# Will this change to a Trainium2 kernel pass its check?

The kernel runs 3 model parts in a row (jina, sd15, granite350) on the 8 cores of one Trainium2 chip. It is written with Tile and Bass and kept as a source tree under src/, which a build step joins into one file. The check builds it, runs it in the instruction-level simulator with the race detector on, and compares the outputs with a reference. The source before the change passes.

## The change

~~~diff
--- a/src/granite/ffn.py
+++ b/src/granite/ffn.py
@@ -46,8 +46,9 @@
                                               in1=a.ap.rearrange("p (m t) -> p m t", m=2), op=ALU.mult))
     mm.free = a.free = (tick,)
     return tick
-def down(k, hidden):
+def down(k, hidden, after):
     nc, g = k.nc, k.g
+    k.dve.wait(*after)
     acc = k.acc.take(k.pe)
     k.pe.wait(g.in_["down"], *hidden)
     done = [k.pe.mark(product(k, acc.ap[:N, b, :], [(g.ghid[:, m, :], g.gwdown[:, m, lo:hi]) for m in range(FM)])) for b, (lo, hi) in enumerate(HALVES)]
--- a/src/granite/plan.py
+++ b/src/granite/plan.py
@@ -10,11 +10,11 @@
     ("gact", "gxn", [N, X], BF), ("gact", "gxT", [128, 5, N], BF), ("gcache", "gt1", [N, 5, 2, 32], F32), ("gcache", "gt2", [N, 5, 2, 32], F32),
     ("gact", "gqd", [N, 5, 2, E], BF), ("gact", "gvn", [N, E], BF), ("gact", "gvx", [128, 2, 128], BF), ("gact", "gst", [128, 2, 8], F32),
     ("gact", "gp", [128, 2, S + 2], BF), ("gact", "gpT", [128, 2, 2, 128], BF), ("gact", "gdn", [128, 2, 128], BF), ("gact", "gmix", [128, 2, N], BF),
-    ("gout", "gwo", [128, KT, D], BF), ("gout", "gg_m", [N, D], BF), ("gffn", "gwgate", [128, KT, 128 * FM], BF), ("gffn", "gwup", [128, KT, 128 * FM], BF),
-    ("gffn", "ghn", [N, D], BF), ("gffn", "gwdown", [128, FM, D], BF), ("gffn", None, 4096, None),
-    ("gffn", "gx2", [N, D], F32),
-    ("gffn", "gh2T", [128, KT, N], BF), ("gffn", "gpart", [N, D], BF),
-    ("gact", "gact", [128, 2, 128], F32), ("gact", "ghid", [128, FM, N], BF), ("gffn", "gy", [16, D], BF),
+    ("gout", "gwo", [128, KT, D], BF), ("gout", "gg_m", [N, D], BF),
+    ("gact", "gact", [128, 2, 128], F32), ("gact", "ghid", [128, FM, N], BF),
+    ("gffn", "gwgate", [128, KT, 128 * FM], BF), ("gffn", "gwup", [128, KT, 128 * FM], BF), ("gffn", "ghn", [N, D], BF),
+    ("gffn", "gwdown", [128, FM, D], BF), ("gffn", None, 8704, None), ("gffn", "gx2", [N, D], F32), ("gffn", None, 512, None),
+    ("gffn", "gpart", [N, D], BF), ("gffn", "gy", [16, D], BF), ("gffn", None, 512, None), ("gffn", "gh2T", [128, KT, N], BF),
 )
 def rings(k):
     g = k.g
--- a/src/jina/qkv.py
+++ b/src/jina/qkv.py
@@ -34,9 +34,9 @@
         j.k_in = k.act.mark(k.nc.scalar.activation(out=j.jkT[:m, c, OWN * half : OWN * half + OWN], in_=slot.ap[:m, :OWN], func=ACTF.Identity,
                                                    bias=column(k, "jina_b_k", c, m)))
         slot.free = (j.k_in,)
-def queries(k, lo, hi):
+def queries(k, lo, hi, which=MS):
     j = k.j
-    for c, at, m in MS:
+    for c, at, m in which:
         slot = k.mm.take(k.pe)
         k.pe.wait(j.w_in["q"], *j.xT_in[lo // 128 : hi // 128])
         done = k.pe.mark(product(k, slot.ap[:m, : hi - lo], [(j.jwq[:, i, at : at + m], j.jxT[:, i, lo:hi]) for i in range(KT)]))
--- a/src/schedule.py
+++ b/src/schedule.py
@@ -76,33 +76,33 @@
     return go
 def jina(k):
     j, s, port, f = k.j, k.s, k.port, hands(k)
-    steps(attend.first_tile(k, lambda: qkv.values(k, 5)), None, None, None, lambda: j.ahead(3), None, None, f("0:3"), None, None, f("0:3"))
-    qkv.queries(k, 128, 384)
+    steps(attend.first_tile(k, lambda: qkv.values(k, 5)), None, None, lambda: qkv.queries(k, 128, 384, qkv.MS[:1]), lambda: j.ahead(3),
+          None, lambda: qkv.queries(k, 128, 384, qkv.MS[1:]), None, None, f("0:3"))
     consts.turn_vectors(k, k.vectors)
     k.arena.use(k, "main")
     k.stream.hold(port["jm0"].here())
     loads.last(k)
     s.w_in = {}
     sloads.take(k, ("g_a", "b_a", "wk", "wq", "wv", "wo"))
-    f("4:10")()
+    f("4:8")()
     j.ga_in, j.ba_in = (consts.spread_row(k, getattr(j, f"j{n}"), j.w_in[n]) for n in ("g_a", "b_a"))
-    f("4:8")()
-    steps(proj.tile(k, 0), None, None, None, lambda: (k.nc.scalar.preload_act_table_set(GELU), f("4:4")()), None, f("0:3"))
+    f("4:4")()
+    j.ahead(2)
+    steps(proj.tile(k, 0), None, None, None, lambda: (k.nc.scalar.preload_act_table_set(GELU), f("0:10")()), None, f("0:3"))
     steps(ffn.up(k, (0,)))
     k.nc.scalar.preload_act_table_set(EXP)
-    f("1:0")()
-    j.ahead(3)
     steps(ffn.down(k, 0))
     j.gm_in, j.bm_in = (consts.spread_row(k, getattr(j, f"j{n}"), j.w_in[n]) for n in ("g_m", "b_m"))
     sloads.spread(k, "g_a", "b_a")
-    f("3:8 3:8 3:10")()
-    steps(finish.tiles(k, (0,), j.jy0), f("2:8"), None, None, f("0:8"))
-    steps(first.normed(k, j.y_in), f("0:10"))
+    f("4:6 6:6")()
+    j.ahead(1)
+    steps(finish.tiles(k, (0,), j.jy0), f("0:6"), None, None, f("0:6"))
+    steps(first.normed(k, j.y_in), f("0:8"))
     k.stream.hold(port["js0"].here())
     sloads.take(k, ("mem", "wck", "wcv"), (j.q_in, j.k_in, j.v_in))
     sloads.take(k, ("g_c", "b_c"))
     sloads.biases(k)
-    f("4:8 4:8 4:8 2:6")()
+    f("4:6 4:6 4:6")()
 def sd15(k):
     j, s, port, f = k.j, k.s, k.port, hands(k)
     turned = first.turned(k, port["sh"].here())
@@ -110,71 +110,72 @@
     k.stream.hold(port["sh"].here())
     sloads.take(k, ("wcq", "wco", "g_m", "b_m", "wgate"))
     sloads.spread(k, "g_c", "b_c")
-    f("0:5")()
+    f("0:4")()
     kT = sattend.keys(k, (*turned, s.w_in["wk"]))
     qT = sattend.queries(k, s.swq, (*turned, s.w_in["wq"]))
     v = sattend.values(k, (*turned, s.w_in["wv"]))
-    f("0:3")()
-    steps(sattend.attend(k, port["srm"], s.skT, lambda r: s.sv[:, r, :], 256, (kT, qT, v), s.smix, s.srm), f("0:18"))
+    f("0:2")()
+    steps(sattend.attend(k, port["srm"], s.skT, lambda r: s.sv[:, r, :], 256, (kT, qT, v), s.smix, s.srm), f("0:14"))
     send(k, port["y0"], ONE, finish.moves_rows(k, (0,), j.jy0), senders=8)
+    f("4:0")()
     sattend.memory(k)
     k.back.until(38)
     attended = last(k)
-    f("2:8 2:10")()
+    f("0:4")()
     k.stream.hold(port["srm"].here())
     gloads.cache(k, "k", attended + tuple(port[p].gone() for p in ("jm0", "jm1", "jm2")))
     sloads.take(k, ("wup", "wdown"))
     gloads.turns(k, attended)
     sloads.spread(k, "g_m", "b_m")
     steps(output.output(k, port["srm"], s.srm, s.swo, "sd15_b_o", s.sx, (s.sg_c, [s.gc_in]), (s.sb_c, [s.bc_in]), (port["sx"].here(), s.w_in["wo"], s.w_in["b_o"])),
-          f("0:10"), f("1:8 1:0"), f("0:3"))
+          f("0:10"), f("0:8"), f("0:3"))
     qT = sattend.queries(k, s.swcq, (*s.hT_in, s.w_in["wcq"]))
-    f("0:4")()
-    steps(sattend.attend(k, port["src"], s.skTm, lambda r: s.svm, 128, (qT, s.mem_in), s.smixc, s.src), f("0:12"), f("1:0"))
-    f("2:4")()
-    turn(k, attended, 0, 1, 2, 3)()
-    f("2:10")()
+    f("0:3")()
+    steps(sattend.attend(k, port["src"], s.skTm, lambda r: s.svm, 128, (qT, s.mem_in), s.smixc, s.src), f("0:12"))
+    f("2:0 4:8")()
     k.stream.hold(port["src"].here())
     steps(output.output(k, port["src"], s.src, s.swco, "sd15_b_co", s.sx2, (s.sg_m, [s.gm_in]), (s.sb_m, [s.bm_in]), (s.x2_in, s.w_in["wco"], s.w_in["b_co"])),
-          f("0:10"), lambda: (k.nc.scalar.preload_act_table_set(GELU), f("1:8 1:0")()), f("0:3"))
+          f("0:10"), lambda: (k.nc.scalar.preload_act_table_set(GELU), f("0:8")()), f("0:3"))
     crossed = last(k)
     steps(sffn.up(k))
-    turn(k, attended, 4, 5)()
     sffn.down(k)
     gloads.cache(k, "v", crossed)
-    f("1:0")()
+    f("3:0 4:4")()
     projected = last(k)
     gloads.projections(k, projected)
     keys.clear_queries(k, projected)
     keys.rotation(k)
-    f("3:4")()
     k.stream.hold(port["srs"].here())
     gloads.output(k, last(k))
     odd, rows = sffn.total(k, port["srs"].here())
     send(k, port["gx"], HALF, sffn.moves_odd(k), odd)
     send(k, port["y1"], ONE, sffn.moves_rows(k), rows, senders=8)
     keys.gain(k)
-    f("4:0")()
-    k.nc.scalar.preload_act_table_set(EXP)
-    turn(k, attended, 6, 7)()
-    over = last(k)
-    for n in ("gate", "up"):
-        gloads.ffn(k, n, over)
+    f("1:0")()
+    turn(k, attended, 0, 1, 2, 3, 4, 5)()
+    k.nc.scalar.preload_act_table_set(EXP)
 def granite(k):
     j, port, f = k.j, k.port, hands(k)
-    steps(gqkv.project(k, port["gx"].here()), f("0:8"), f("0:4"))
+    steps(gqkv.project(k, port["gx"].here()), f("0:10"))
+    turn(k, (), 6, 7)()
     steps(gqkv.rotate(k), f("0:6"), f("0:2"))
     gqkv.new_values(k)
     got = [gattend.scores(k, t) for t in range(2)]
     steps(gattend.weights(k, 0, *got[0]))
     steps(gattend.weights(k, 1, *got[1]), f("0:4"))
     gattend.mixing(k)
-    f("6:4")()
+    k.nc.scalar.preload_act_table_set(GELU)
+    f("7:0")()
+    k.nc.scalar.preload_act_table_set(EXP)
     over = last(k)
-    gloads.ffn(k, "down", over + tuple(port[p].gone() for p in ("js1", "js2")))
+    for n in ("gate", "up"):
+        gloads.ffn(k, n, over)
     steps(gffn.output(k, port["grm"].here(), over), f("0:10"), f("0:8"), f("0:4"))
+    f("6:0")()
+    over = last(k)
+    gloads.ffn(k, "down", over)
     hidden = [gffn.up(k, b) for b in range(2)]
-    send(k, port["grs"], HALF, gffn.moves(k), (gffn.down(k, hidden),))
+    send(k, port["grs"], HALF, gffn.moves(k), (gffn.down(k, hidden, over),))
     f("5:10")()
 def end(k):
     port = k.port
~~~

## Review

The diff moves gact, ghid, gwgate, gwup, ghn, gx2, gh2T, gpart and gy in src/granite/plan.py and changes the byte gaps between them. What does the rest of that file place in the same regions, and how large are the tiles in bytes?

~~~text
$ cat -n src/granite/plan.py | sed -n '1,50p'
1	from src.common.base import BF, F32
2	from src.common.order import Ring, split
3	from src.granite.config import D, E, FM, G, KT, N, PAIRS, S, X
4	PLAN = (
5	    ("keep", "gx", [N, X], BF), ("keep", "grm", [128, KT, N], BF), ("keep", "grs", [N, D], BF),
6	    ("gcache", "gkc", [128, PAIRS, 2, 2 * E], BF), ("gturn", "gvc", [128, PAIRS, 2, 2 * E], BF), ("gcache", "gcs", [N, 2, 32], BF),
7	    ("gcache", "grot", [N, 2, 2, 32], F32),
8	    ("gcache", "gkT", [128, PAIRS, S + 2], BF),
9	    ("gqkv", "gwqkv", [128, KT, 384], BF), ("gqkv", "gqb", [128, 2, 16, 128], BF),
10	    ("gact", "gxn", [N, X], BF), ("gact", "gxT", [128, 5, N], BF), ("gcache", "gt1", [N, 5, 2, 32], F32), ("gcache", "gt2", [N, 5, 2, 32], F32),
11	    ("gact", "gqd", [N, 5, 2, E], BF), ("gact", "gvn", [N, E], BF), ("gact", "gvx", [128, 2, 128], BF), ("gact", "gst", [128, 2, 8], F32),
12	    ("gact", "gp", [128, 2, S + 2], BF), ("gact", "gpT", [128, 2, 2, 128], BF), ("gact", "gdn", [128, 2, 128], BF), ("gact", "gmix", [128, 2, N], BF),
13	    ("gout", "gwo", [128, KT, D], BF), ("gout", "gg_m", [N, D], BF), ("gffn", "gwgate", [128, KT, 128 * FM], BF), ("gffn", "gwup", [128, KT, 128 * FM], BF),
14	    ("gffn", "ghn", [N, D], BF), ("gffn", "gwdown", [128, FM, D], BF), ("gffn", None, 4096, None),
15	    ("gffn", "gx2", [N, D], F32),
16	    ("gffn", "gh2T", [128, KT, N], BF), ("gffn", "gpart", [N, D], BF),
17	    ("gact", "gact", [128, 2, 128], F32), ("gact", "ghid", [128, FM, N], BF), ("gffn", "gy", [16, D], BF),
18	)
19	def rings(k):
20	    g = k.g
21	    g.in_ = {}
22	    g.st, g.p, g.act = (Ring(g, n, split(2)) for n in ("gst", "gp", "gact"))
23	    g.weights_in = [None] * 2
~~~

The file lists one PLAN of (region, name, shape, dtype) and shows no offsets. Following PLAN and the names gact, gout, gffn: where are the regions given their memory, and who reads the plan?

~~~text
$ grep -rnE 'PLAN|arena|"(gffn|gact|gout|gqkv|gcache|gturn)"|^(D|E|FM|G|KT|N|PAIRS|S|X|D, |E, |N, |S, |KT, ).* = ' src
src/schedule.py:3:from src.common.arena import Arena
src/schedule.py:13:EXP, GELU = "natural_log_exp_and_others", "gelu_apprx_tanh_and_others"
src/schedule.py:72:        k.arena.use(k, "back")
src/schedule.py:75:        k.arena.use(k, "main")
src/schedule.py:82:    k.arena.use(k, "main")
src/schedule.py:186:        k.arena = Arena(k, stack)
src/schedule.py:187:        for space, plan in ((k, consts.PLAN), (k.j, jplan.PLAN), (k.s, splan.PLAN), (k.g, gplan.PLAN)):
src/schedule.py:188:            k.arena.fill(space, plan)
src/schedule.py:189:        k.arena.banks(k)
src/schedule.py:195:            k.arena.rows(k, i, out.shape)
src/common/section.py:12:    k.arena.named()
src/common/section.py:17:        done[fin, len(k.lanes)] = k.arena.named()
src/common/base.py:4:ENG = mybir.EngineType
src/common/arena.py:12:    "gcache": (28928, 43200), "gqkv": (72128, 16896), "gffn": (89024, 54336),
src/common/arena.py:14:    "gturn": (164096, 16512), "gact": (180608, 11200), "gout": (191808, 19200),
src/common/arena.py:16:SIZE = 212736
src/common/arena.py:21:        stack.enter_context(k.nc.sbuf_tensor("arena", [128, SIZE // 4], F32))
src/common/stream.py:1:DEPTH = 24
src/common/consts.py:4:PLAN = (
src/common/background.py:6:            self.k.arena.use(self.k, "back")
src/common/background.py:9:            self.k.arena.use(self.k, "main")
src/jina/config.py:2:EPS = 1e-5
src/jina/config.py:3:SCALE = 0.125
src/jina/config.py:5:KT = D // 128
src/jina/config.py:7:FM = F // 4 // 128
src/jina/config.py:9:SPEC = {
src/jina/plan.py:4:PLAN = (
src/sd15/config.py:2:EPS = 1e-5
src/sd15/config.py:3:SCALE = 0.111803399
src/sd15/config.py:5:KT = D // 128
src/sd15/config.py:6:FM = F // 4 // 128
src/sd15/config.py:9:SPEC = {
src/sd15/plan.py:5:PLAN = (
src/build.py:3:The modules import each other as usual, by full path: "from src.common.arena import place", "from src.common import arena".
src/build.py:13:SRC = Path(__file__).resolve().parent
src/build.py:14:NAME = (SRC / "NAME").read_text().strip()
src/granite/config.py:2:EPS = 1e-6
src/granite/config.py:3:SCALE = 0.0625
src/granite/config.py:5:KT = D // 128
src/granite/config.py:6:N = B // 2
(58 lines in all)
~~~

The memory is set in src/common/arena.py: gffn is (89024, 54336), gact (180608, 11200), gout (191808, 19200). How does fill place names and gaps, does it guard against overflow, and where do the sd15 and jina regions overlap these ranges?

~~~text
$ cat -n src/common/arena.py | sed -n '1,75p'
1	from contextlib import ExitStack
2	from concourse import mybir
3	from src.common.base import BF, F32, Space
4	from src.common.order import Ring
5	ZONES = {
6	    "keep": (0, 28928),
7	    "att": (28928, 43200),
8	    "pro": (72128, 16896),
9	    "ffn": (89024, 54336),
10	    "short": (143360, 20736),
11	    "sd": (164096, 47104),
12	    "gcache": (28928, 43200), "gqkv": (72128, 16896), "gffn": (89024, 54336),
13	    "sact": (143360, 13824), "sfirst": (157184, 6912), "slate": (157184, 6912),
14	    "gturn": (164096, 16512), "gact": (180608, 11200), "gout": (191808, 19200),
15	}
16	SIZE = 212736
17	class Arena:
18	    def __init__(self, k, stack: ExitStack):
19	        self.nc, self.tensors, self.dram = k.nc, [], []
20	        self.base = -(-k.nc.sbuf_base // 32) * 32
21	        stack.enter_context(k.nc.sbuf_tensor("arena", [128, SIZE // 4], F32))
22	        self.used = {z: 0 for z in ZONES}
23	        self.psum = stack.enter_context(k.nc.psum_tensor("banks", [128, 8, 512], F32))
24	        k.tensors["psum"] = self.psum
25	    def place(self, space, zone, name, shape, dtype):
26	        first, size = ZONES[zone]
27	        at = self.used[zone]
28	        n = mybir.dt.size(dtype)
29	        for d in shape[1:]:
30	            n *= d
31	        self.used[zone] = at + -(-n // 32) * 32
32	        assert self.used[zone] <= size, f"zone {zone} is full at {name}: {self.used[zone]}"
33	        t = self.nc.alloc_sbuf_tensor_at(name, list(shape), dtype, offset=self.base + first + at)
34	        self.tensors.append(t)
35	        space.tensors[name] = t
36	    def fill(self, space, plan):
37	        for zone, name, shape, dtype in plan:
38	            if name is None:
39	                self.used[zone] += shape
40	            else:
41	                self.place(space, zone, name, shape, dtype)
42	    def named(self):
43	        names, Space.named = Space.named, set()
44	        return [t[:] for t in [*self.tensors, self.psum, *self.dram] if t.name in names]
45	    def rows(self, k, i, shape):
46	        t = self.nc.dram_tensor(f"rows_{i}", list(shape), BF)
47	        self.dram.append(t)
48	        k.tensors[f"y{i}"] = t
49	    def banks(self, k):
50	        one = Ring(k, "psum", lambda p: [p[:, i, :] for i in range(4)])
51	        two = Ring(k, "psum", lambda p: [p[:, 4:6, :], p[:, 6:8, :]])
52	        low, high = one.part(0, 1), one.part(2, 3)
53	        self.sets = {"all": (low, high, two), "main": (high, high, two.part(0)), "back": (low, low, two.part(1))}
54	        self.use(k, "all")
55	    def use(self, k, name):
56	        k.tr, k.mm, k.acc = self.sets[name]
~~~

The file listing showed src/jina/plan.py, src/sd15/plan.py and src/granite/config.py beside the arena. What shapes do the plans list, and what values have D, E, FM, KT, N, S and X?

~~~text
$ grep -rnE '\("[a-z0-9]+", ("[a-z0-9_]+"|None), |^[A-Z][A-Za-z0-9, ]* = ' src/granite
src/granite/config.py:1:B, D, G, E, S, F = 128, 1024, 4, 64, 256, 2048
src/granite/config.py:2:EPS = 1e-6
src/granite/config.py:3:SCALE = 0.0625
src/granite/config.py:4:RES = 0.263
src/granite/config.py:5:KT = D // 128
src/granite/config.py:6:N = B // 2
src/granite/config.py:7:PAIRS = N // 2
src/granite/config.py:8:FM = F // 4 // 128
src/granite/config.py:9:X = 640
src/granite/config.py:11:SPEC = {
src/granite/config.py:16:VECTORS = [("granite350_g_a", 1024, 128)]
src/granite/plan.py:4:PLAN = (
src/granite/plan.py:5:    ("keep", "gx", [N, X], BF), ("keep", "grm", [128, KT, N], BF), ("keep", "grs", [N, D], BF),
src/granite/plan.py:6:    ("gcache", "gkc", [128, PAIRS, 2, 2 * E], BF), ("gturn", "gvc", [128, PAIRS, 2, 2 * E], BF), ("gcache", "gcs", [N, 2, 32], BF),
src/granite/plan.py:7:    ("gcache", "grot", [N, 2, 2, 32], F32),
src/granite/plan.py:9:    ("gqkv", "gwqkv", [128, KT, 384], BF), ("gqkv", "gqb", [128, 2, 16, 128], BF),
src/granite/plan.py:10:    ("gact", "gxn", [N, X], BF), ("gact", "gxT", [128, 5, N], BF), ("gcache", "gt1", [N, 5, 2, 32], F32), ("gcache", "gt2", [N, 5, 2, 32], F32),
src/granite/plan.py:11:    ("gact", "gqd", [N, 5, 2, E], BF), ("gact", "gvn", [N, E], BF), ("gact", "gvx", [128, 2, 128], BF), ("gact", "gst", [128, 2, 8], F32),
src/granite/plan.py:12:    ("gact", "gp", [128, 2, S + 2], BF), ("gact", "gpT", [128, 2, 2, 128], BF), ("gact", "gdn", [128, 2, 128], BF), ("gact", "gmix", [128, 2, N], BF),
src/granite/plan.py:13:    ("gout", "gwo", [128, KT, D], BF), ("gout", "gg_m", [N, D], BF), ("gffn", "gwgate", [128, KT, 128 * FM], BF), ("gffn", "gwup", [128, KT, 128 * FM], BF),
src/granite/plan.py:14:    ("gffn", "ghn", [N, D], BF), ("gffn", "gwdown", [128, FM, D], BF), ("gffn", None, 4096, None),
src/granite/plan.py:15:    ("gffn", "gx2", [N, D], F32),
src/granite/plan.py:16:    ("gffn", "gh2T", [128, KT, N], BF), ("gffn", "gpart", [N, D], BF),
src/granite/plan.py:17:    ("gact", "gact", [128, 2, 128], F32), ("gact", "ghid", [128, FM, N], BF), ("gffn", "gy", [16, D], BF),
src/granite/plan.py:22:    g.st, g.p, g.act = (Ring(g, n, split(2)) for n in ("gst", "gp", "gact"))
src/granite/ffn.py:5:HALVES = ((0, 512), (512, 1024))
src/granite/ffn.py:6:PARTS = ((0, 512, 0), (512, X, 512), (X, D, 0))
~~~

Fill places in PLAN order, rounds to 32 bytes; a gap only adds. New gffn: gwdown 18432-26624, gx2 35328-39424, gpart 39936-41984, gy 41984-44032, gh2T 44544-45568, below 54336. Zones ffn and gffn both start at 89024. Following ffn in the listed src/jina/plan.py: which jina tiles occupy those offsets?

~~~text
$ cat -n src/jina/plan.py | sed -n '1,45p'
1	from src.common.base import BF, F32
2	from src.common.order import Ring, split
3	from src.jina.config import D, FM, KT, OWN, T
4	PLAN = (
5	    ("keep", "jrm", [128, 3, 6, 128], BF), ("keep", "jrs", [128, 3, D], BF),
6	    ("short", "jx_other", [128, 3, D], BF), ("short", "jxT", [128, KT, T], BF),
7	    ("short", "jwq", [128, KT, 192], BF), ("short", "jwk", [128, KT, 192], BF), ("short", "jwv", [128, KT, 192], BF),
8	    ("att", "jkT", [128, 2, T], BF), ("att", "jqT", [128, 2, OWN], BF), ("att", "jv", [128, 6, 192], BF),
9	    ("att", "jposk", [128, T], F32), ("att", "jposq", [128, 3], F32), ("att", "jslope", [128, 4], BF), ("att", "jslopef", [128, 4], F32),
10	    ("att", "jgap", [128, 3, T], F32), ("att", "jbias", [128, 3, T], F32), ("att", "js", [128, 2, T], F32),
11	    ("att", "jp", [128, 2, T], BF), ("att", "jpT", [128, 2, 6, 128], BF), ("att", "jst", [128, 4, 4], F32),
12	    ("att", "jmix", [128, 2, 192], BF), ("att", "jmab", [128, 3, 128], BF), ("att", "jmc", [64, 3, 128], BF),
13	    ("pro", "jx", [128, 3, D], BF), ("pro", "jwo", [128, 6, D], BF), ("pro", "jg_a", [128, D], BF), ("pro", "jb_a", [128, D], BF),
14	    ("ffn", "jwgate", [128, KT, 128 * FM], BF), ("ffn", "jwup", [128, KT, 128 * FM], BF), ("ffn", "jwdown", [128, FM, D], BF),
15	    ("ffn", "jg_m", [64, D], BF), ("ffn", "jb_m", [64, D], BF),
16	    ("ffn", "jx1", [128, 3, D], BF), ("ffn", "jx1T", [128, KT, OWN], BF),
17	    ("ffn", "jhid", [128, FM, OWN], BF), ("ffn", "jg", [128, 2, 256], F32),
18	    ("ffn", "jpart", [128, 3, D], BF), ("ffn", "jy0", [32, D], BF), ("ffn", "jy12", [64, D], BF),
19	)
20	def rings(k):
21	    j = k.j
22	    j.bias, j.s, j.p, j.pT = (Ring(j, n, split(c)) for n, c in (("jbias", 3), ("js", 2), ("jp", 2), ("jpT", 2)))
23	    j.st, j.gact = Ring(j, "jst", split(4)), Ring(j, "jg", split(2))
24	    j.mix, j.gap = Ring(j, "jmix", split(2)), Ring(j, "jgap", split(3))
25	    j.xT_in, j.x1T_in, j.hid_in = [None] * 6, [None] * 3, [None] * 3
~~~

With KT=D//128, new gx2 starts where jx1T does, gpart and gy lie in jhid, gh2T starts at jg, if D=768, FM=6, OWN=384 (likely, unread). Following the hunk on down: which engines write gpart, gh2T, ghid and gwdown, and with which waits?

~~~text
$ cat -n src/granite/ffn.py | sed -n '1,75p'
1	from src.common.base import ACTF, ALU
2	from src.common.blocks import copy, product, turned_halves
3	from src.granite.config import D, FM, KT, N, RES, X
4	from src.granite.qkv import inverse_rms
5	HALVES = ((0, 512), (512, 1024))
6	PARTS = ((0, 512, 0), (512, X, 512), (X, D, 0))
7	def output(k, arrived, after):
8	    nc, g = k.nc, k.g
9	    k.dve.wait(*after)
10	    acc = k.acc.take(k.pe)
11	    k.pe.wait(arrived, g.in_["o"])
12	    done = [k.pe.mark(product(k, acc.ap[:N, b, :], [(g.grm[:, c, :], g.gwo[:, c, lo:hi]) for c in range(KT)])) for b, (lo, hi) in enumerate(HALVES)]
13	    yield
14	    for lo, hi, at in PARTS:
15	        b = lo // 512
16	        k.dve.wait(done[b])
17	        inst = nc.vector.scalar_tensor_tensor(out=g.gx2[:, lo:hi], in0=acc.ap[:N, b, lo - 512 * b : hi - 512 * b], scalar=RES,
18	                                              in1=g.gx[:, at : at + hi - lo], op0=ALU.mult, op1=ALU.add)
19	    tick = k.dve.then(inst)
20	    acc.free = (tick,)
21	    st = k.ln_ring.take(k.dve, k.act)
22	    root = inverse_rms(k, st.ap, [(g.gx2[:, lo:hi], g.ghn[:, lo:hi]) for lo, hi in HALVES], tick)
23	    yield
24	    k.dve.wait(root, g.in_["g_m"])
25	    ticks = [k.dve.mark(nc.vector.scalar_tensor_tensor(out=g.ghn[:, lo:hi], in0=g.gx2[:, lo:hi], scalar=st.ap[:N, 15:16], in1=g.gg_m[:, lo:hi],
26	                                                       op0=ALU.mult, op1=ALU.mult)) for lo, hi in HALVES]
27	    st.free = (ticks[-1],)
28	    yield
29	    g.h2_in = turned_halves(k, g.ghn, lambda b: g.gh2T[:, 4 * b : 4 * b + 4, :], [(t,) for t in ticks], KT, N)[1]
30	    k.act.wait(ticks[-1])
31	    g.x2_in = k.act.mark(nc.scalar.activation(out=g.gx2, in_=g.gx2, func=ACTF.Copy, scale=0.25))
32	    yield
33	def up(k, b):
34	    nc, g = k.nc, k.g
35	    mm = k.mm.take(k.pe)
36	    k.pe.wait(g.in_["gate"], g.in_["up"], *g.h2_in)
37	    for c, w in ((0, g.gwgate), (1, g.gwup)):
38	        for m in range(2):
39	            at = 128 * (2 * b + m)
40	            inst = product(k, mm.ap[:, 128 * c + N * m : 128 * c + N * m + N], [(w[:, i, at : at + 128], g.gh2T[:, i, :]) for i in range(KT)])
41	    a = g.act.take(k.act)
42	    k.act.wait(k.pe.mark(inst))
43	    tick = k.act.mark(nc.scalar.activation(out=a.ap, in_=mm.ap[:, 0:128], func=ACTF.Silu))
44	    k.dve.wait(tick)
45	    tick = k.dve.mark(nc.vector.tensor_tensor(out=g.ghid[:, 2 * b : 2 * b + 2, :], in0=mm.ap[:, 128:256].rearrange("p (m t) -> p m t", m=2),
46	                                              in1=a.ap.rearrange("p (m t) -> p m t", m=2), op=ALU.mult))
47	    mm.free = a.free = (tick,)
48	    return tick
49	def down(k, hidden):
50	    nc, g = k.nc, k.g
51	    acc = k.acc.take(k.pe)
52	    k.pe.wait(g.in_["down"], *hidden)
53	    done = [k.pe.mark(product(k, acc.ap[:N, b, :], [(g.ghid[:, m, :], g.gwdown[:, m, lo:hi]) for m in range(FM)])) for b, (lo, hi) in enumerate(HALVES)]
54	    k.dve.wait(g.x2_in)
55	    for b, (lo, hi) in enumerate(HALVES):
56	        k.dve.wait(done[b])
57	        inst = nc.vector.scalar_tensor_tensor(out=g.gpart[:, lo:hi], in0=acc.ap[:N, b, :], scalar=RES, in1=g.gx2[:, lo:hi], op0=ALU.mult, op1=ALU.add)
58	    tick = k.dve.mark(inst)
59	    acc.free = (tick,)
60	    return tick
61	def moves(k):
62	    def of(me):
63	        lo = 16 * (me // 2)
64	        return [(to, k.g.gpart[16 * (to // 2) : 16 * (to // 2) + 16, :], k.g.grs[lo : lo + 16, :], 4) for to in range(me % 2, 8, 2)]
65	    return of
66	def total(k, arrived):
67	    g, ticks = k.g, []
68	    acc = k.acc.take(k.pe)
69	    k.pe.wait(arrived)
70	    for b, ((lo, hi), lane) in enumerate(zip(HALVES, (k.act, k.dve))):
71	        lane.wait(k.pe.mark(product(k, acc.ap[:16, b, :], [(k.stack16, g.grs[:, lo:hi])])))
72	        ticks.append(copy(k, lane, g.gy[:, lo:hi], acc.ap[:16, b, :]))
73	    acc.free = tuple(ticks)
74	    return ticks
75	def moves_rows(k):
~~~

The schedule hunks move f(...) counts, last(k) and the loads. What do f, last and turn do, and what order of sections does the background worker run?

~~~text
$ cat -n src/schedule.py | sed -n '1,80p'
1	from contextlib import ExitStack
2	from src.common import consts, exchange
3	from src.common.arena import Arena
4	from src.common.background import Background, steps, weave
5	from src.common.base import BF, Kit
6	from src.common.exchange import ALL, HALF, ONE, send
7	from src.common.section import deliver, lanes, section
8	from src.common.stream import Stream
9	from src.granite import attend as gattend, config as gconfig, ffn as gffn, keys, loads as gloads, plan as gplan, qkv as gqkv
10	from src.jina import attend, config as jconfig, ffn, finish, loads, plan as jplan, proj, qkv
11	from src.sd15 import attend as sattend, config as sconfig, ffn as sffn, first, loads as sloads, output, plan as splan
12	PORTS = "jm0 jm1 jm2 js0 js1 js2 y0 sh sx srm src srs y1 gx grm grs y2".split()
13	EXP, GELU = "natural_log_exp_and_others", "gelu_apprx_tanh_and_others"
14	def start(k):
15	    j, s = k.j, k.s
16	    k.nc.scalar.preload_act_table_set(EXP)
17	    consts.build(k)
18	    consts.clear_rows(k, j.jposk, j.jg_a, j.jb_a, j.jg_m, j.jb_m, s.sg_a, s.sb_a, s.sg_c, s.sb_c, s.sg_m, s.sb_m)
19	    loads.early(k)
20	    loads.small(k)
21	    k.vectors = consts.vectors(k, jconfig.VECTORS + sconfig.VECTORS + gconfig.VECTORS, 64)
22	    loads.later(k)
23	    consts.warm(k, 9)
24	def project(k):
25	    j = k.j
26	    qkv.tile(k, 0)
27	    consts.warm(k, 14)
28	    qkv.tile(k, 1)
29	    qkv.tile(k, 2)
30	    consts.warm(k, 6)
31	    qkv.values(k, 0)
32	    consts.turn_vectors(k, k.first_vectors)
33	    qkv.prepare(k)
34	    qkv.values(k, 1)
35	    attend.positions(k)
36	    qkv.values(k, 2)
37	    qkv.keys(k, 0)
38	    qkv.tile(k, 3)
39	    gaps = [attend.gaps(k, t) for t in range(3)]
40	    j.made = [attend.bias(k, gaps[0], hd) for hd in range(3)]
41	    for t in (4, 5):
42	        qkv.tile(k, t)
43	        qkv.values(k, t - 1)
44	    qkv.keys(k, 1)
45	    qkv.queries(k, 0, 128)
46	    heads = iter([(t, hd) for hd in range(3) for t in (1, 2)])
47	    j.ahead = lambda n: j.made.extend(attend.bias(k, gaps[t], hd) for t, hd in [next(heads) for _ in range(n)])
48	def last(k):
49	    return tuple((lane.sem, lane.n) for lane in (k.pe, k.act, k.dve, k.pool))
50	def others(k):
51	    j = k.j
52	    yield from weave(2, *(attend.tile(k, t, lambda: j.made.pop(0)) for t in (1, 2)))
53	    yield from proj.tile_apart(k, 1)
54	    yield from proj.tile_apart(k, 2)
55	    yield from ffn.up(k, (1, 2))
56	    yield from ffn.down(k, 1)
57	    yield from ffn.down(k, 2)
58	    yield from finish.tiles(k, (1, 2), j.jy12)
59	    send(k, k.port["y0"], ONE, finish.moves_rows(k, (1, 2), j.jy12), (j.y_in,), senders=8)
60	    yield
61	def hands(k):
62	    def f(plan):
63	        def go():
64	            for n, m in (p.split(":") for p in plan.split()):
65	                k.back.fill(int(n))
66	                if int(m):
67	                    consts.warm(k, int(m))
68	        return go
69	    return f
70	def turn(k, after, *which):
71	    def go():
72	        k.arena.use(k, "back")
73	        for i in which:
74	            keys.turned(k, i, k.dve if i % 2 else k.act, after)
75	        k.arena.use(k, "main")
76	    return go
77	def jina(k):
78	    j, s, port, f = k.j, k.s, k.port, hands(k)
79	    steps(attend.first_tile(k, lambda: qkv.values(k, 5)), None, None, None, lambda: j.ahead(3), None, None, f("0:3"), None, None, f("0:3"))
80	    qkv.queries(k, 128, 384)
~~~

gpart is written by dve, gh2T by turned_halves; dve also writes ghn and gx2, and act rescales gx2 at line 31. Dangers now: background others() may not have finished proj, up or down when projections, gate, up, output or down touch pro, jwgate, jwup, jg, jx1T, jhid, jwdown. How do fill and until count yields?

~~~text
$ cat -n src/common/background.py | sed -n '1,60p'
1	class Background:
2	    def __init__(self, k, steps):
3	        self.k, self.steps, self.count = k, steps, 0
4	    def fill(self, n=1):
5	        if n:
6	            self.k.arena.use(self.k, "back")
7	            for _ in range(n):
8	                self.count += next(self.steps, self) is not self
9	            self.k.arena.use(self.k, "main")
10	    def until(self, count):
11	        self.fill(max(0, count - self.count))
12	def weave(lag, *stages):
13	    waiting = [(i * lag, s) for i, s in enumerate(stages)]
14	    while waiting:
15	        for i, (behind, s) in enumerate(list(waiting)):
16	            if behind:
17	                waiting[i] = behind - 1, s
18	            elif next(s, waiting) is waiting:
19	                waiting[i] = None
20	            else:
21	                yield
22	        waiting = [w for w in waiting if w]
23	def steps(stage, *between):
24	    for i, _ in enumerate(stage):
25	        if i < len(between) and between[i]:
26	            between[i]()
~~~

Following others() in src/schedule.py, which calls attend.tile, proj.tile_apart, ffn.up, ffn.down and finish.tiles: how many yields does each have in src/jina, and under which loops?

~~~text
$ grep -rnE 'yield|^def |^ +for .*:$|range\(|FM =|^B|^D|^F|OWN =' src/jina
src/jina/proj.py:7:def product_and_moments(k, t, out):
src/jina/proj.py:12:    for b, (lo, hi) in enumerate(HALVES):
src/jina/proj.py:15:    for b, (lo, hi) in enumerate(HALVES):
src/jina/proj.py:16:        done.append(k.pe.mark(product(k, acc.ap[:, b, :384], [(j.jrm[:, t, p, :], j.jwo[:, p, lo:hi]) for p in range(KT)], opens=False)))
src/jina/proj.py:17:        yield
src/jina/proj.py:20:    for b in (0, 1):
src/jina/proj.py:23:    yield
src/jina/proj.py:25:    yield
src/jina/proj.py:27:def tile(k, t):
src/jina/proj.py:29:    yield from product_and_moments(k, t, got)
src/jina/proj.py:34:    yield
src/jina/proj.py:36:    yield
src/jina/proj.py:37:def tile_apart(k, t):
src/jina/proj.py:39:    yield from product_and_moments(k, t, got)
src/jina/proj.py:44:    for v, _, lo, hi in parts:
src/jina/proj.py:47:    yield
src/jina/proj.py:51:    yield
src/jina/proj.py:53:    yield
src/jina/config.py:6:OWN = T // 2
src/jina/config.py:7:FM = F // 4 // 128
src/jina/config.py:14:FIRST = [("jina_b_k", 192, 128), ("jina_b_q", 192, 128), ("jina_b_v", 192, 128)]
src/jina/config.py:16:def first(h, t):
src/jina/plan.py:20:def rings(k):
src/jina/finish.py:5:def tiles(k, ts, out):
src/jina/finish.py:11:    for b, (lo, hi) in enumerate(HALVES):
src/jina/finish.py:12:        for i, t in enumerate(ts):
src/jina/finish.py:15:    yield
src/jina/finish.py:18:    for b in (0, 1):
src/jina/finish.py:21:    yield
src/jina/finish.py:23:    yield
src/jina/finish.py:28:    yield
src/jina/finish.py:29:def moves_rows(k, ts, out):
src/jina/ffn.py:7:def up(k, ts):
src/jina/ffn.py:20:        for t in ts:
src/jina/ffn.py:23:    for m in range(FM):
src/jina/ffn.py:25:        for c, w in ((0, j.jwgate), (1, j.jwup)):
src/jina/ffn.py:26:            inst = product(k, mm.ap[:, 256 * c : 256 * c + n], [(w[:, i, 128 * m : 128 * m + 128], j.jx1T[:, i, lo:hi]) for i in range(KT)])
src/jina/ffn.py:31:        yield
src/jina/ffn.py:33:    yield
src/jina/ffn.py:34:def down(k, t):
(108 lines in all)
~~~

fill advances others() one yield each; with tile_apart 7 yields and up FM plus 1, the diff gives 38, 44, 51, 52, 59, 65, 70 as background counts. ahead(2) now comes at count 8, ahead(1) at 18. When does attend.tile pop a bias, free its slot and yield, and what do the queries calls meet?

~~~text
$ cat -n src/jina/attend.py | sed -n '28,107p'
28	    k.pe.wait(j.q_in, j.k_in)
29	    q = j.jqT[lo : lo + 64, c, 128 * t : 128 * t + 128]
30	    for n in (0, 1):
31	        mm = nc.tensor.matmul(acc.ap[:, n, :384], lhsT=q, rhs=j.jkT[lo : lo + 64, c, 384 * n : 384 * n + 384], start=True, stop=True)
32	    done = k.pe.mark(mm)
33	    yield
34	    s, st = j.s.take(k.dve), j.st.take(k.dve)
35	    k.dve.wait(done, b[1])
36	    tick = k.dve.mark(nc.vector.tensor_tensor_reduce(out=s.ap.rearrange("p (b n) -> p b n", b=2), in0=acc.ap[:, :, :384], in1=b[0].ap.rearrange("p (b n) -> p b n", b=2),
37	                                                     scale=1.0, scalar=3.0e38, op0=ALU.add, op1=ALU.min, accum_out=st.ap[:, 0:1]))
38	    acc.free = b[0].free = (tick,)
39	    yield
40	    p = j.p.take(k.act)
41	    k.act.wait(tick)
42	    tick = k.act.mark(nc.scalar.activation(out=p.ap, in_=s.ap, func=ACTF.Exp, scale=-1.0, bias=st.ap[:, 0:1], accum_out=st.ap[:, 1:2]))
43	    s.free = (tick,)
44	    got += [p, st, tick]
45	    yield
46	def mixing(k, hd, t, got, mix, lanes=None):
47	    nc, j = k.nc, k.j
48	    p, st, tick = got
49	    k.pe.wait(tick)
50	    pT = j.pT.take(k.act, k.dve)
51	    k.dve.wait(tick)
52	    rec = k.dve.mark(nc.vector.reciprocal(out=st.ap[:, 2:3], in_=st.ap[:, 1:2]))
53	    p.free, moved = turned_halves(k, p.ap, lambda b: pT.ap[:, 3 * b : 3 * b + 3, :], lanes=lanes)
54	    yield
55	    mm = k.mm.take(k.pe)
56	    k.pe.wait(*moved, j.v_in)
57	    done = k.pe.mark(product(k, mm.ap[:, :E], [(pT.ap[:, r, :], j.jv[:, r, E * hd : E * hd + E]) for r in range(6)]))
58	    pT.free = (done,)
59	    yield
60	    k.act.wait(done, rec)
61	    tick = k.act.mark(nc.scalar.activation(out=mix.ap[:, E * hd : E * hd + E], in_=mm.ap[:, :E], func=ACTF.Copy, scale=st.ap[:, 2:3]))
62	    mm.free = st.free = (tick,)
63	    mix.free = (tick,)
64	    yield
65	def turned(k, t, mix):
66	    nc, j = k.nc, k.j
67	    ta, tc = k.tr.take(k.pe), k.tr.take(k.pe)
68	    k.pe.wait(*mix.free)
69	    a = k.pe.mark(nc.tensor.transpose(ta.bf[:, 0:128], mix.ap[:, 0:128], k.ident))
70	    c = k.pe.mark(nc.tensor.transpose(tc.bf[:64, 0:128], mix.ap[:, 128:192], k.ident))
71	    mix.free = (c,)
72	    k.act.wait(a)
73	    k.dve.wait(c, k.cols_in)
74	    a = k.act.mark(nc.scalar.activation(out=j.jmab[:, t, :], in_=ta.bf[:, 0:128], func=ACTF.Identity, bias=column(k, "jina_b_v", 0)))
75	    c = k.dve.mark(nc.vector.tensor_scalar(out=j.jmc[:, t, :], in0=tc.bf[:64, 0:128], scalar1=column(k, "jina_b_v", 1, 64), scalar2=None, op0=ALU.add))
76	    ta.free, tc.free = (a,), (c,)
77	    send(k, k.port[f"jm{t}"], HALF, moves(k, t), (a, c))
78	    yield
79	def first_tile(k, filler):
80	    mix, made = k.j.mix.take(k.act), k.j.made
81	    got = [[] for _ in range(HEADS)]
82	    sc = [scores(k, hd, 0, made.pop(0), got[hd]) for hd in range(HEADS)]
83	    mx = [mixing(k, hd, 0, got[hd], mix) for hd in range(HEADS)]
84	    for stage in (sc[0], sc[0], sc[0], sc[1], sc[1], sc[1]):
85	        next(stage)
86	    filler()
87	    for stage in (sc[2], sc[2], mx[0], sc[2], mx[0], mx[1], mx[0], mx[1], mx[2], mx[1], mx[2], mx[2]):
88	        next(stage)
89	        yield
90	    yield from turned(k, 0, mix)
91	def tile(k, t, made):
92	    mix = k.j.mix.take(k.act)
93	    for hd in range(HEADS):
94	        got = []
95	        yield from scores(k, hd, t, made(), got)
96	        yield from mixing(k, hd, t, got, mix, (k.act, k.act))
97	    yield from turned(k, t, mix)
98	def moves(k, t):
99	    j = k.j
100	    def of(me):
101	        q = me // 2
102	        lo = 64 * (q % 2)
103	        return [piece for to in range(me % 2, 8, 2) for piece in (
104	            (to, j.jmab[:, t, :], j.jrm[:, t, q, :], 3), (to, j.jmc[:, t, :], j.jrm[lo : lo + 64, t, 4 + q // 2, :], 1))]
105	    return of
~~~

tile yields 19 times, so two tiles give 38. Biases free at steps 2, 6, 13 and are popped at 11, 16, 23, 28, which ahead(2) at 8 and ahead(1) at 18 respect. tile_apart spans 39-45 and 46-52, but projected is taken at 51 (before the change: 52). What does its seventh step touch?

~~~text
$ cat -n src/jina/proj.py | sed -n '1,60p'
1	from src.common import norm
2	from src.common.base import ACTF, ALU
3	from src.common.consts import bias_pair
4	from src.common.blocks import product, turned_halves
5	from src.jina.config import D, EPS, KT
6	HALVES = ((0, 384), (384, 768))
7	def product_and_moments(k, t, out):
8	    j = k.j
9	    acc = k.acc.take(k.pe)
10	    k.pe.wait(*j.wo_in, j.w_in["b_o"], j.x_in[t], k.consts_in)
11	    done = []
12	    for b, (lo, hi) in enumerate(HALVES):
13	        product(k, acc.ap[:, b, :384], [bias_pair(k, "jina_b_o", lo, hi), (k.ident, j.jx[:, t, lo:hi])], closes=False)
14	    k.pe.wait(k.port[f"jm{t}"].here())
15	    for b, (lo, hi) in enumerate(HALVES):
16	        done.append(k.pe.mark(product(k, acc.ap[:, b, :384], [(j.jrm[:, t, p, :], j.jwo[:, p, lo:hi]) for p in range(KT)], opens=False)))
17	        yield
18	    parts = [(acc.ap[:, b, :384],) * 2 + HALVES[b] for b in (0, 1)]
19	    st = k.ln_ring.take(k.dve, k.act)
20	    for b in (0, 1):
21	        tick = norm.stats(k, st.ap, b, parts[b][0], done[b])
22	    tick = norm.moments(k, st.ap, tick, 2, 128)
23	    yield
24	    root = norm.inverse_root(k, st.ap, tick, 128, EPS)
25	    yield
26	    out += [acc, parts, st, root]
27	def tile(k, t):
28	    j, got = k.j, []
29	    yield from product_and_moments(k, t, got)
30	    acc, parts, st, root = got
31	    k.dve.wait(j.ga_in, j.ba_in)
32	    ready = norm.gained(k, j.jx1[:, t, :], parts, st.ap, root, j.jg_a, j.jb_a, 128)
33	    acc.free = st.free = (ready[-1],)
34	    yield
35	    j.x1T_in[t] = turned_halves(k, j.jx1[:, t, :], lambda b: j.jx1T[:, 3 * b : 3 * b + 3, 128 * t : 128 * t + 128], [(r,) for r in ready])[1]
36	    yield
37	def tile_apart(k, t):
38	    nc, j, got = k.nc, k.j, []
39	    yield from product_and_moments(k, t, got)
40	    acc, parts, st, root = got
41	    out = j.jx1[:, t, :]
42	    k.dve.wait(root)
43	    k.act.wait(k.dve.mark(nc.vector.scalar_tensor_tensor(out=st.ap[:, 11:12], in0=st.ap[:, 12:13], scalar=-1.0, in1=st.ap[:, 15:16], op0=ALU.mult, op1=ALU.mult)))
44	    for v, _, lo, hi in parts:
45	        tick = k.act.mark(nc.scalar.activation(out=out[:, lo:hi], in_=v, func=ACTF.Identity, scale=st.ap[:, 15:16], bias=st.ap[:, 11:12]))
46	    acc.free = st.free = (tick,)
47	    yield
48	    k.pool.wait(tick, j.ga_in, j.ba_in)
49	    k.pool.then(nc.gpsimd.tensor_tensor(out=out, in0=out, in1=j.jg_a, op=ALU.mult))
50	    tick = k.pool.mark(nc.gpsimd.tensor_tensor(out=out, in0=out, in1=j.jb_a, op=ALU.add))
51	    yield
52	    j.x1T_in[t] = turned_halves(k, out, lambda b: j.jx1T[:, 3 * b : 3 * b + 3, 128 * t : 128 * t + 128], ((tick,), (tick,)), lanes=(k.act, k.act))[1]
53	    yield
~~~

The background counts 59 and 65 must close ffn.up and both ffn.down before gate, up, down loads and gx2, gh2T, gpart writes. Following others() and the yields at lines 31 and 33 of src/jina/ffn.py: where do down's yields fall, and what reads jhid, jx1T, jwdown, jg?

~~~text
$ cat -n src/jina/ffn.py | sed -n '1,60p'
1	from src.common.base import ACTF, ALU
2	from src.common.blocks import copy, product
3	from src.common.consts import bias_pair, column
4	from src.common.exchange import HALF, send
5	from src.jina.config import FM, KT
6	from src.jina.proj import HALVES
7	def up(k, ts):
8	    nc, j = k.nc, k.j
9	    lo, hi = 128 * ts[0], 128 * ts[-1] + 128
10	    n = hi - lo
11	    k.pe.wait(j.w_in["gate"], j.w_in["up"], *(tick for t in ts for tick in j.x1T_in[t]))
12	    def gate(m, mm, done):
13	        g = j.gact.take(k.act)
14	        k.act.wait(done)
15	        tick = k.act.mark(nc.scalar.activation(out=g.ap[:, :n], in_=mm.ap[:, :n], func=ACTF.Gelu_apprx_tanh, bias=column(k, "jina_b_gate", m)))
16	        k.dve.wait(tick)
17	        tick = k.dve.mark(nc.vector.scalar_tensor_tensor(out=j.jhid[:, m, lo:hi], in0=mm.ap[:, 256 : 256 + n], scalar=column(k, "jina_b_up", m),
18	                                                         in1=g.ap[:, :n], op0=ALU.add, op1=ALU.mult))
19	        mm.free = g.free = (tick,)
20	        for t in ts:
21	            j.hid_in[t] = tick
22	    behind = None
23	    for m in range(FM):
24	        mm = k.mm.take(k.pe)
25	        for c, w in ((0, j.jwgate), (1, j.jwup)):
26	            inst = product(k, mm.ap[:, 256 * c : 256 * c + n], [(w[:, i, 128 * m : 128 * m + 128], j.jx1T[:, i, lo:hi]) for i in range(KT)])
27	        done = k.pe.mark(inst)
28	        if behind:
29	            gate(*behind)
30	        behind = m, mm, done
31	        yield
32	    gate(*behind)
33	    yield
34	def down(k, t):
35	    j = k.j
36	    acc = k.acc.take(k.pe)
37	    k.pe.wait(j.w_in["down"], j.w_in["b_down"])
38	    for b, (lo, hi) in enumerate(HALVES):
39	        product(k, acc.ap[:, b, :384], [bias_pair(k, "jina_b_down", lo, hi, True), (k.quarter, j.jx1[:, t, lo:hi])], closes=False)
40	    k.pe.wait(j.hid_in[t])
41	    done, ticks = [], []
42	    for b, (lo, hi) in enumerate(HALVES):
43	        pairs = [(j.jhid[:, m, 128 * t : 128 * t + 128], j.jwdown[:, m, lo:hi]) for m in range(FM)]
44	        done.append(k.pe.mark(product(k, acc.ap[:, b, :384], pairs, opens=False)))
45	        yield
46	    for b, (lo, hi) in enumerate(HALVES):
47	        lane = (k.act, k.dve)[b]
48	        lane.wait(done[b])
49	        ticks.append(copy(k, lane, j.jpart[:, t, lo:hi], acc.ap[:, b, :384]))
50	    acc.free = tuple(ticks)
51	    send(k, k.port[f"js{t}"], HALF, moves(k, t), ticks)
52	    yield
53	def moves(k, t):
54	    def of(me):
55	        lo = 32 * (me // 2)
56	        return [(to, k.j.jpart[32 * (to // 2) : 32 * (to // 2) + 32, t, :], k.j.jrs[lo : lo + 32, t, :], 4) for to in range(me % 2, 8, 2)]
57	    return of
~~~

The lines answer both questions. tile_apart's seventh step (src/jina/proj.py:52) reads jx1 and writes jx1T, both outside zone pro. down yields three times, so counts 59 and 65 close up and both downs, with FM=6. Not read: keys.turned, Stream, granite loads, the value of jina FM. Does the changed kernel pass the check?

## Verdict

1. Change: granite ffn tiles move, background steps come later, and the waits on js1 and js2 gone fall away. 2. Bytes in zone ffn, with jina D=768, FM=6, OWN=384 (FM likely): jx1 30720-35328, jx1T to 39936, jhid to 44544, jg to 46592, jpart to 51200. New gx2 35328-39424 lies in jx1T, gpart and gy 39936-44032 in jhid, gh2T 44544-45568 in jg. 3. Weightiest: background not finished. Counts: 38 attention (two tiles of 19), 44, 51, 52, 59, 65. At 59 up (7 steps) is done; over then guards gate, up and output's dve. At 65 both downs (3 each, src/jina/ffn.py:34-52) are done; over guards the gwdown load and, by the new dve wait, gpart. jx1 and jpart are not overwritten, so losing gone opens nothing. 4. projected at 51: step 7 of proj.tile_apart (line 52) touches no pro tile. 5. Bias slots: freed at steps 2, 6, 13, before ahead(2) at 8 and ahead(1) at 18; pops at 16, 23, 28 find them. 6. Split queries: the mm slot held by mixing is the other of two. 7. ln_ring is held at no stop of the background; at count 8 mixing holds a low bank, but at count 52, where turn runs on those banks, none is held. turn 6,7 with empty after follows turns 0-5, which put the wait on act and dve; keys.turned, Stream and the granite loads stay unread, likely harmless.

Forecast: passes.

## The check

~~~text
tile_stack_jina_sd15_granite350.py: 35 modules, 1618 lines
Relative error of output 0 in the simulator: 4.811e-03
Relative error of output 1 in the simulator: 7.692e-03
Relative error of output 2 in the simulator: 8.052e-03
1 passed
~~~

## What the pass rests on

The kernel passes, as answered. The safety likely rests on the count 65 reached by f("6:0") in granite() before last(k) and the down load. What do these lines and end() look like, so that a patch can move only that count?

~~~text
$ cat -n src/schedule.py | sed -n '148,205p'
148	    k.stream.hold(port["srs"].here())
149	    gloads.output(k, last(k))
150	    odd, rows = sffn.total(k, port["srs"].here())
151	    send(k, port["gx"], HALF, sffn.moves_odd(k), odd)
152	    send(k, port["y1"], ONE, sffn.moves_rows(k), rows, senders=8)
153	    keys.gain(k)
154	    f("1:0")()
155	    turn(k, attended, 0, 1, 2, 3, 4, 5)()
156	    k.nc.scalar.preload_act_table_set(EXP)
157	def granite(k):
158	    j, port, f = k.j, k.port, hands(k)
159	    steps(gqkv.project(k, port["gx"].here()), f("0:10"))
160	    turn(k, (), 6, 7)()
161	    steps(gqkv.rotate(k), f("0:6"), f("0:2"))
162	    gqkv.new_values(k)
163	    got = [gattend.scores(k, t) for t in range(2)]
164	    steps(gattend.weights(k, 0, *got[0]))
165	    steps(gattend.weights(k, 1, *got[1]), f("0:4"))
166	    gattend.mixing(k)
167	    k.nc.scalar.preload_act_table_set(GELU)
168	    f("7:0")()
169	    k.nc.scalar.preload_act_table_set(EXP)
170	    over = last(k)
171	    for n in ("gate", "up"):
172	        gloads.ffn(k, n, over)
173	    steps(gffn.output(k, port["grm"].here(), over), f("0:10"), f("0:8"), f("0:4"))
174	    f("6:0")()
175	    over = last(k)
176	    gloads.ffn(k, "down", over)
177	    hidden = [gffn.up(k, b) for b in range(2)]
178	    send(k, port["grs"], HALF, gffn.moves(k), (gffn.down(k, hidden, over),))
179	    f("5:10")()
180	def end(k):
181	    port = k.port
182	    send(k, port["y2"], ONE, gffn.moves_rows(k), gffn.total(k, port["grs"].here()), senders=8)
183	    exchange.settle(k)
184	def run(tc, ins, outs):
185	    k = Kit(tc, ins, outs)
186	    with ExitStack() as stack:
187	        k.arena = Arena(k, stack)
188	        for space, plan in ((k, consts.PLAN), (k.j, jplan.PLAN), (k.s, splan.PLAN), (k.g, gplan.PLAN)):
189	            k.arena.fill(space, plan)
190	        k.arena.banks(k)
191	        jplan.rings(k)
192	        splan.rings(k)
193	        gplan.rings(k)
194	        consts.rings(k)
195	        for i, out in enumerate(outs):
196	            k.arena.rows(k, i, out.shape)
197	        lanes(k)
198	        k.stream = Stream(k)
199	        exchange.ports(k, PORTS)
200	        k.back = Background(k, others(k))
201	        with section(k, "jina"):
202	            start(k)
203	            project(k)
204	            jina(k)
205	        with section(k, "sd15"):
~~~

The lines show that f("6:0") at line 174 is followed by last(k) and the down load, and that end() fills nothing. The patch moves two steps of the background from line 174 to line 179. How does the check fail when ffn.down(k, 2) is left half done at the load?

f("6:0") at line 174 brings the background to count 65, so both calls of jina ffn.down have read jhid and jwdown before last(k) is taken for the gwdown load and for gpart. With f("4:0") the count is 63: the second half of ffn.down(k, 2), lines 42-44 of src/jina/ffn.py, comes after gwdown has been loaded over jwdown and after gpart has been written into jhid. It then should read bytes last written through gwdown or gpart, so the check should stop on a bad read.

~~~diff
--- a/src/schedule.py
+++ b/src/schedule.py
@@ -171,12 +171,12 @@
     for n in ("gate", "up"):
         gloads.ffn(k, n, over)
     steps(gffn.output(k, port["grm"].here(), over), f("0:10"), f("0:8"), f("0:4"))
-    f("6:0")()
+    f("4:0")()
     over = last(k)
     gloads.ffn(k, "down", over)
     hidden = [gffn.up(k, b) for b in range(2)]
     send(k, port["grs"], HALF, gffn.moves(k), (gffn.down(k, hidden, over),))
-    f("5:10")()
+    f("7:10")()
 def end(k):
     port = k.port
     send(k, port["y2"], ONE, gffn.moves_rows(k), gffn.total(k, port["grs"].here()), senders=8)
~~~

Bad read: a matmul of jina ffn.down(k, 2) reads jwdown or jhid where gwdown or gpart wrote last, reported as potentially conflicting. The build itself succeeds.

~~~text
tile_stack_jina_sd15_granite350.py: 35 modules, 1618 lines
E   concourse.bass_interp.WorkerRaceCondition: Worker process crashed during simulation: 1 (exit code 1), 2 (exit code 1), 3 (exit code 1), 4 (exit code 1), 5 (exit code 1), 6 (exit code 1), 7 (exit code 1), 8 (exit code 1)
E   Worker 1 raised bass_rust.RaceCondition: Single-core race (core 0)
E   READ(timed_kernel/jhid_142) without proper synchronization with prior op WRITE(timed_kernel/gpart_221) which is DVE instruction #187, but this READ is only synchronized with DVE instructions through #186.
E   Prior Instruction I-7769 : DVE TensorScalarPtr wait:S[lane_pe]>=189 out=[dt.bfloat16@timed_kernel/gpart_221_set:[[1024, 64], [1, 512]]] in=[dt.float32@banks_set+2048:[[4096, 64], [1, 512]], 0.263, dt.float32@timed_kernel/gx2_220_set:[[1024, 64], [1, 512]]] op0=AluOpType.mult reverse0=False op1=AluOpType.add reverse1=False apply_transpose=False is_tensor_scalar_addr=False is_scalar_tensor_tensor=True is_tensor_tensor_scan=False negate_second_output=False  layer=timed_kernel
E   Current Instruction I-8031 :  PE Matmult out=[dt.float32@banks_set+3584:[[4096, 128], [1, 384]]] in=[dt.bfloat16@timed_kernel/jwdown_137_set+384:[[4608, 128], [1, 384]], dt.bfloat16@timed_kernel/jhid_142_set+256:[[2304, 128], [1, 128]]] start_tensor_calc=False stop_tensor_calc=False tile_size=(128, 128) tile_position=(0, 0)  layer=timed_kernel
E   Prior WRITE AP: PhysicalAccessPattern(ap=[[1024, 64], [1, 512]], offset=0, dtype=dt.bfloat16, dynamic_ap_info=None, memref='timed_kernel/gpart_221', memsetref='timed_kernel/gpart_221_set', shape_register=None, bass_ap=None)
E   Current READ AP: PhysicalAccessPattern(ap=[[2304, 128], [1, 128]], offset=256, dtype=dt.bfloat16, dynamic_ap_info=None, memref='timed_kernel/jhid_142', memsetref='timed_kernel/jhid_142_set', shape_register=None, bass_ap=None)
E   Shadow view of prior WRITE:1630
E   Shadow view of current READ:1595
E   Prior Instruction Traceback:
E     File "test_sim_stack_jina_sd15_granite350.py", line 1161, in test_tile_stack_jina_sd15_granite350
E       _rtest()
E     File "test_sim_stack_jina_sd15_granite350.py", line 867, in test_tile_stack_jina_sd15_granite350
E       _ret = tile_stack_jina_sd15_granite350_kernel(tc, ins, outs)
E     File "src/main.py:8, in tile_stack_jina_sd15_granite350_kernel
E       schedule__run(tc, ins, outs)
E     File "src/schedule.py:208, in schedule__run
E       schedule__granite(k)
E     File "src/schedule.py:178, in schedule__granite
E       common_exchange__send(k, port["grs"], common_exchange__HALF, granite_ffn__moves(k), (granite_ffn__down(k, hidden, over),))
E     File "src/granite/ffn.py:58, in granite_ffn__down
E       inst = nc.vector.scalar_tensor_tensor(out=g.gpart[:, lo:hi], in0=acc.ap[:granite_config__N, b, :], scalar=granite_config__RES, in1=g.gx2[:, lo:hi], op0=common_base__ALU.mult, op1=common_base__ALU.add)
E   Current Instruction Traceback:
E     File "test_sim_stack_jina_sd15_granite350.py", line 1161, in test_tile_stack_jina_sd15_granite350
E       _rtest()
E     File "test_sim_stack_jina_sd15_granite350.py", line 867, in test_tile_stack_jina_sd15_granite350
E       _ret = tile_stack_jina_sd15_granite350_kernel(tc, ins, outs)
E     File "src/main.py:8, in tile_stack_jina_sd15_granite350_kernel
E       schedule__run(tc, ins, outs)
E     File "src/schedule.py:208, in schedule__run
E       schedule__granite(k)
E     File "src/schedule.py:179, in schedule__granite
E       f("7:10")()
E     File "src/schedule.py:65, in go
E       k.back.fill(int(n))
E     File "src/common/background.py:8, in fill
E       self.count += next(self.steps, self) is not self
E     File "src/schedule.py:57, in schedule__others
E       yield from jina_ffn__down(k, 2)
E     File "src/jina/ffn.py:44, in jina_ffn__down
...
E     File "src/common/blocks.py:4, in common_blocks__product
E       mm = k.nc.tensor.matmul(out, lhsT=a, rhs=b, start=opens and i == 0, stop=closes and i == last)
E   caused by RuntimeError: in instruction I-8031: OpDebugInfo(OpDebugInfoData { op_name: None, tensorizer_id: None, filename: Some("tile_stack_jina_sd15_granite350.py"), lineno: Some(336), bass_funcname: Some("common_blocks__product"), kernel_name: Some("test_tile_stack_jina_sd15_granite350:timed_kernel"), 
E   (The other workers' errors are in this exception's `raised`, and on stderr.)
1 failed
~~~

## Why

The changed kernel passes with gpart (src/granite/plan.py) in the bytes of jhid (src/jina/plan.py). In granite() of src/schedule.py, f("6:0") issues the jina ffn.down steps of tiles 1 and 2, which read jhid and jwdown, before last(k), the gwdown load and the write of gpart. With two of those steps moved behind gffn.down the check failed. That run does not isolate the added k.dve.wait(*after) or the gwdown load.

The try expected a bad read; the run ended in a RaceCondition: the matmul's read of jhid was synchronized with DVE only through #186, and the write of gpart is #187.

With the jina down steps issued before the granite down load, the source before the change and the changed version passed; with two of them after gffn.down, the kernel raced.

Read before the verdict: src/granite/plan.py:1-50, src/common/arena.py:1-75, src/jina/plan.py:1-45, src/granite/ffn.py:1-75, src/schedule.py:1-80, src/common/background.py:1-60, src/jina/attend.py:28-107, src/jina/proj.py:1-60, src/jina/ffn.py:1-60.
